# Will this change to a Trainium2 kernel pass its check?

The kernel runs 3 model parts in a row (dcn, ernie, nllbd) on the 8 cores of one Trainium2 chip. It is written with Tile and Bass and kept as a source tree under src/, which a build step joins into one file. The check builds it, runs it in the instruction-level simulator with the race detector on, and compares the outputs with a reference. The source before the change passes.

## The change

~~~diff
--- a/src/ernie/out.py
+++ b/src/ernie/out.py
@@ -1,4 +1,5 @@
 from src.common.matmul import accumulate
+from src.common.order import mark
 from src.common.shapes import BF16, F32, P
 def block(k, ex, b):
     nc, parts, mid, rows = k.nc, k.arena[f"ernie.d_all{b}"], k.arena[f"ernie.mid{b}"], k.arena[f"ernie.y{b}"]
@@ -7,7 +8,8 @@
     yT = k.tmp([P, 8, 2, 16], BF16, "yT")
     for odd in range(2):
         pick = lambda ap: ap.rearrange("p (c t two) -> p c t two", c=8, two=2)[:, :, :, odd]
-        nc.vector.tensor_add(yT[:, :, odd, :], pick(acc[:]), pick(mid[:]))
+        inst = nc.vector.tensor_add(yT[:, :, odd, :], pick(acc[:]), pick(mid[:]))
+    mark(k, f"out{b}", inst)
     yield
     ps = k.arena.bank("tp", [32, 8, P], BF16)
     for c in range(8):
--- a/src/ernie/plan.py
+++ b/src/ernie/plan.py
@@ -2,44 +2,48 @@
 from src.common.shapes import F32, P
 from src.common.stream import Load
 from src.ernie.config import BLOCKS, TOKENS
+START = ("nllbd.memory", "ernie.attn1", "tail1")
+ATTN = ("ernie.attn0", "ernie.attn1", "tail2")
+MIXED = ("ernie.attn0", "tail1", "tail2")
+MID = ("ernie.attn1", "tail2", "tail2")
+FFN = ("ernie.ffn0", "tail2", "tail3")
+OUT = ("ernie.ffn0", "tail3", "tail3")
 COLUMNS = [("ernie_g_a", 8), ("ernie_g_m", 8)]
 ROWS = []
 LOADS = [
-    Load("ernie.w_q", "ernie_w_q", (P, 8, 256), "dcn.cross1", "ernie.ffn0", after="c1"),
-    Load("ernie.w_k", "ernie_w_k", (P, 8, P), "dcn.cross1", "ernie.ffn0", after="c1"),
-    Load("ernie.w_v", "ernie_w_v", (P, 8, P), "dcn.cross1", "ernie.ffn0", after="c1"),
-    Load("ernie.w_o", "ernie_w_o", (P, 2, 1024), "dcn.cross1", "ernie.attn2", after="c1"),
-    Load("ernie.w_gate", "ernie_w_gate", (P, 8, 384), "ernie.attn0", "ernie.ffn2", after="qkv0"),
-    Load("ernie.w_up", "ernie_w_up", (P, 8, 384), "ernie.attn0", "ernie.ffn2", after="qkv0"),
-    Load("ernie.w_down", "ernie_w_down", (P, 3, 1024), "ernie.attn0", "ernie.ffn2", after="qkv0"),
+    Load("ernie.w_q", "ernie_w_q", (P, 8, 256), "dcn.cross1", "tail1", after="c1"),
+    Load("ernie.w_k", "ernie_w_k", (P, 8, P), "dcn.cross1", "tail1", after="c1"),
+    Load("ernie.w_v", "ernie_w_v", (P, 8, P), "dcn.cross1", "tail1", after="c1"),
+    Load("ernie.w_o", "ernie_w_o", (P, 2, 1024), "dcn.cross1", "tail2", after="c1"),
+    Load("ernie.w_gate", "ernie_w_gate", (P, 8, 384), "ernie.attn0", "tail3", after="qkv0"),
+    Load("ernie.w_up", "ernie_w_up", (P, 8, 384), "ernie.attn0", "tail3", after="qkv0"),
+    Load("ernie.w_down", "ernie_w_down", (P, 3, 1024), "ernie.attn0", "tail3", after="qkv0"),
 ]
-LAST = "ernie.out2"
-WOVEN = ("nllbd.memory", "ernie.attn0", "ernie.ffn0")
 BUFFERS = [b for load in LOADS for b in load.buffers()] + [
     Buf("ernie.angles", (P, 2, 6, 64), "start", "dcn.deep2"),
     *(Buf(f"ernie.angles{i}", (P, 6, 64, 2), "dcn.deep2", "dcn.deep2") for i in range(2)),
-    Buf("ernie.cos", (P, TOKENS), "dcn.deep2", "ernie.ffn0"),
-    Buf("ernie.sin", (P, TOKENS), "dcn.deep2", "ernie.ffn0"),
-    Buf("ernie.x", (P, 8, P), "dcn.hand", "ernie.mid2"),
-    Buf("ernie.kT", (P, TOKENS), "ernie.attn0", "ernie.attn2"),
-    Buf("ernie.v", (P, 6, P), "ernie.attn0", "ernie.attn2"),
+    Buf("ernie.cos", (P, TOKENS), "dcn.deep2", "tail1"),
+    Buf("ernie.sin", (P, TOKENS), "dcn.deep2", "tail1"),
+    Buf("ernie.x", (P, 8, P), "dcn.hand", "tail2"),
+    Buf("ernie.kT", (P, TOKENS), "nllbd.memory", "tail2"),
+    Buf("ernie.v", (P, 6, P), "nllbd.memory", "tail2"),
 ]
 for b in range(BLOCKS):
     BUFFERS += [
-        Buf(f"ernie.raw{b}", (P, 4, 256), WOVEN[b], WOVEN[b] if b == 2 else f"ernie.attn{b}"),
-        Buf(f"ernie.q{b}", (P, 2, 256), WOVEN[b], f"ernie.attn{b}"),
-        Buf(f"ernie.mix{b}", (P, 2, 256), f"ernie.attn{b}", f"ernie.attn{b}"),
-        *(Buf(f"ernie.probs{b}{h}", (P, 256 * b + 256), f"ernie.attn{b}", f"ernie.attn{b}") for h in range(2)),
-        *(Buf(f"ernie.probsT{b}{l}", (P, 2 * b + 2, 2, P), f"ernie.attn{b}", f"ernie.attn{b}") for l in range(2)),
-        Buf(f"ernie.in{b}", (P, 256), "dcn.hand", "ernie.ffn0"),
-        Buf(f"ernie.in_all{b}", (P, 8, 256), "dcn.hand", f"ernie.attn{b}"),
-        Buf(f"ernie.o_send{b}", (P, 8, 256), f"ernie.attn{b}", LAST if b else "ernie.ffn0"),
-        Buf(f"ernie.o_all{b}", (P, 8, 256), "dcn.hand", f"ernie.mid{b}"),
-        Buf(f"ernie.mid{b}", (P, 256), f"ernie.mid{b}", f"ernie.out{b}", F32),
-        Buf(f"ernie.h{b}", (P, 256), f"ernie.mid{b}", LAST),
-        Buf(f"ernie.h_all{b}", (P, 8, 256), "dcn.hand", f"ernie.ffn{b}"),
-        Buf(f"ernie.d_send{b}", (P, 8, 256), f"ernie.ffn{b}", LAST),
-        Buf(f"ernie.d_all{b}", (P, 8, 256), "dcn.hand", f"ernie.out{b}"),
-        Buf(f"ernie.y{b}", (32, 1024), f"ernie.out{b}", LAST),
+        Buf(f"ernie.in{b}", (P, 256), "dcn.hand", "ernie.attn1"),
+        Buf(f"ernie.in_all{b}", (P, 8, 256), "dcn.hand", START[b]),
+        Buf(f"ernie.raw{b}", (P, 4, 256), START[b], START[b]),
+        Buf(f"ernie.q{b}", (P, 2, 256), START[b], MIXED[b]),
+        *(Buf(f"ernie.probs{b}{h}", (P, 256 * b + 256), ATTN[b], MIXED[b]) for h in range(2)),
+        *(Buf(f"ernie.probsT{b}{l}", (P, 2 * b + 2, 2, P), ATTN[b], MIXED[b]) for l in range(2)),
+        Buf(f"ernie.mix{b}", (P, 2, 256), ATTN[b], MIXED[b]),
+        Buf(f"ernie.o_send{b}", (P, 8, 256), MIXED[b], FFN[b]),
+        Buf(f"ernie.o_all{b}", (P, 8, 256), "dcn.hand", MID[b]),
+        Buf(f"ernie.mid{b}", (P, 256), MID[b], OUT[b], F32),
+        Buf(f"ernie.h{b}", (P, 256), MID[b], "tail1" if b == 0 else "tail3"),
+        Buf(f"ernie.h_all{b}", (P, 8, 256), "dcn.hand", FFN[b]),
+        Buf(f"ernie.d_send{b}", (P, 8, 256), FFN[b], "tail2" if b == 0 else "tail3"),
+        Buf(f"ernie.d_all{b}", (P, 8, 256), "dcn.hand", OUT[b]),
+        Buf(f"ernie.y{b}", (32, 1024), OUT[b], "tail2" if b == 0 else "tail3"),
     ]
 
--- a/src/main.py
+++ b/src/main.py
@@ -19,7 +19,7 @@
 def tile_stack_dcn_ernie_nllbd_kernel(tc, ins, outs):
     last = ORDER[-1][-1]
     bufs = BUFFERS + consts.buffers(last)
-    bufs += Vectors.buffers("early", "start", "dcn.x", last) + Vectors.buffers("late", "ernie.attn1", "ernie.attn1", last)
+    bufs += Vectors.buffers("early", "start", "dcn.x", last) + Vectors.buffers("late", "ernie.attn1", "ernie.ffn0", last)
     with (
         tc.sbuf_pool(name="arena", bufs=1) as sbuf,
         tc.sbuf_pool(name="work", bufs=2) as work,
--- a/src/nllbd/flow.py
+++ b/src/nllbd/flow.py
@@ -1,18 +1,12 @@
 from src.nllbd import attn_out, cross_attn, ffn, out, self_attn
-def layer(k, ex, at):
-    at("nllbd.self")
+def layer(k, ex):
     yield from self_attn.mix(k, ex)
     yield
-    at("nllbd.self_out")
     yield from attn_out.add(k, ex, "o", "nllbd.mix_all", "nllbd.x", "nllbd.x1")
-    at("nllbd.cross")
     yield from cross_attn.mix(k, ex)
     yield
-    at("nllbd.cross_out")
     yield from attn_out.add(k, ex, "co", "nllbd.cmix_all", "nllbd.x1", "nllbd.x2")
-    at("nllbd.ffn")
     yield from ffn.partial(k, ex)
     yield
-    at("nllbd.out")
     yield from out.output(k, ex)
 
--- a/src/nllbd/plan.py
+++ b/src/nllbd/plan.py
@@ -8,38 +8,38 @@
 EARLY_COLUMNS = [("nllbd_b_ck", 1)]
 EARLY_ROWS = [[("nllbd_b_cv", 0)]]
 LOADS = [
-    Load("nllbd.mem", "nllbd_mem", (P, 3, 1024), "ernie.attn0", "ernie.attn0", after="qkv0"),
-    Load("nllbd.w_ck", "nllbd_w_ck", (P, 8, P), "ernie.attn0", "ernie.attn1", after="qkv0"),
-    Load("nllbd.w_cv", "nllbd_w_cv", (P, 8, P), "ernie.attn0", "ernie.attn1", after="qkv0"),
-    Load("nllbd.w_q", "nllbd_w_q", (P, 8, P), "ernie.attn0", "nllbd.self", after="qkv0"),
-    Load("nllbd.w_k", "nllbd_w_k", (P, 8, P), "ernie.attn0", "nllbd.self", after="qkv0"),
-    Load("nllbd.w_v", "nllbd_w_v", (P, 8, P), "ernie.attn0", "nllbd.self", after="qkv0"),
-    Load("nllbd.w_o", "nllbd_w_o", (P, 8, P), "ernie.attn0", "nllbd.self_out", after="qkv0"),
-    Load("nllbd.w_cq", "nllbd_w_cq", (P, 8, P), "ernie.attn0", "nllbd.cross", after="qkv0"),
-    Load("nllbd.w_co", "nllbd_w_co", (P, 8, P), "ernie.attn0", "nllbd.cross_out", after="qkv0"),
-    Load("nllbd.w_up", "nllbd_w_up", (P, 8, 512), "ernie.ffn0", "nllbd.ffn", after="ffn0"),
-    Load("nllbd.w_down", "nllbd_w_down", (P, 4, 1024), "ernie.ffn0", "nllbd.ffn", after="ffn0"),
+    Load("nllbd.mem", "nllbd_mem", (P, 3, 1024), "ernie.attn0", "ernie.ffn0", after="qkv0"),
+    Load("nllbd.w_ck", "nllbd_w_ck", (P, 8, P), "ernie.attn0", "ernie.ffn0", after="qkv0"),
+    Load("nllbd.w_cv", "nllbd_w_cv", (P, 8, P), "ernie.attn0", "ernie.ffn0", after="qkv0"),
+    Load("nllbd.w_q", "nllbd_w_q", (P, 8, P), "ernie.attn0", "tail2", after="qkv0"),
+    Load("nllbd.w_k", "nllbd_w_k", (P, 8, P), "ernie.attn0", "tail2", after="qkv0"),
+    Load("nllbd.w_v", "nllbd_w_v", (P, 8, P), "ernie.attn0", "tail2", after="qkv0"),
+    Load("nllbd.w_o", "nllbd_w_o", (P, 8, P), "ernie.attn0", "tail2", after="qkv0"),
+    Load("nllbd.w_cq", "nllbd_w_cq", (P, 8, P), "ernie.attn0", "tail3", after="qkv0"),
+    Load("nllbd.w_co", "nllbd_w_co", (P, 8, P), "ernie.attn0", "tail3", after="qkv0"),
+    Load("nllbd.w_up", "nllbd_w_up", (P, 8, 512), "ernie.out0", "tail3", after="out0"),
+    Load("nllbd.w_down", "nllbd_w_down", (P, 4, 1024), "ernie.out0", "tail3", after="out0"),
 ]
 BUFFERS = [b for load in LOADS for b in load.buffers()] + [
-    Buf("nllbd.memT", (P, 8, MEMORY), "nllbd.memory", "ernie.attn1"),
-    Buf("nllbd.kcT", (P, MEMORY), "nllbd.memory", "nllbd.cross"),
-    Buf("nllbd.vc", (P, 3, P), "nllbd.memory", "nllbd.cross"),
-    Buf("nllbd.x", (P, 1024), "dcn.hand", "nllbd.self_out"),
-    Buf("nllbd.q", (P, 2, N), "nllbd.memory", "nllbd.cross"),
-    Buf("nllbd.mix", (P, N), "nllbd.self", "nllbd.self_out"),
-    Buf("nllbd.mix_all", (P, 8, N), "dcn.hand", "nllbd.self_out"),
-    Buf("nllbd.o", (N, P), "nllbd.self_out", "nllbd.self_out"),
-    Buf("nllbd.o_all", (N, 8, P), "dcn.hand", "nllbd.self_out"),
-    Buf("nllbd.x1", (N, 1024), "nllbd.self_out", "nllbd.cross_out", F32),
-    Buf("nllbd.cmix", (P, N), "nllbd.cross", "nllbd.cross_out"),
-    Buf("nllbd.cmix_all", (P, 8, N), "dcn.hand", "nllbd.cross_out"),
-    Buf("nllbd.co", (N, P), "nllbd.cross_out", "nllbd.cross_out"),
-    Buf("nllbd.co_all", (N, 8, P), "dcn.hand", "nllbd.cross_out"),
-    Buf("nllbd.x2", (N, 1024), "nllbd.cross_out", "nllbd.out", F32),
-    Buf("nllbd.part", (N, 8, P), "nllbd.ffn", "nllbd.out"),
-    Buf("nllbd.part_all", (N, 8, P), "dcn.hand", "nllbd.out"),
-    Buf("nllbd.sum", (N, P), "nllbd.out", "nllbd.out", F32),
-    Buf("nllbd.sum_all", (N, 8, P), "dcn.hand", "nllbd.out", F32),
-    Buf("nllbd.y", (N, 1024), "nllbd.out", "nllbd.out"),
+    Buf("nllbd.memT", (P, 8, MEMORY), "ernie.attn1", "ernie.ffn0"),
+    Buf("nllbd.kcT", (P, MEMORY), "ernie.attn1", "tail3"),
+    Buf("nllbd.vc", (P, 3, P), "ernie.attn1", "tail3"),
+    Buf("nllbd.x", (P, 1024), "dcn.hand", "tail2"),
+    Buf("nllbd.q", (P, 2, N), "tail1", "tail3"),
+    Buf("nllbd.mix", (P, N), "tail1", "tail3"),
+    Buf("nllbd.mix_all", (P, 8, N), "dcn.hand", "tail2"),
+    Buf("nllbd.o", (N, P), "tail1", "tail3"),
+    Buf("nllbd.o_all", (N, 8, P), "dcn.hand", "tail2"),
+    Buf("nllbd.x1", (N, 1024), "tail1", "tail3", F32),
+    Buf("nllbd.cmix", (P, N), "tail2", "tail3"),
+    Buf("nllbd.cmix_all", (P, 8, N), "dcn.hand", "tail3"),
+    Buf("nllbd.co", (N, P), "tail2", "tail3"),
+    Buf("nllbd.co_all", (N, 8, P), "dcn.hand", "tail3"),
+    Buf("nllbd.x2", (N, 1024), "tail2", "tail3", F32),
+    Buf("nllbd.part", (N, 8, P), "tail3", "tail3"),
+    Buf("nllbd.part_all", (N, 8, P), "dcn.hand", "tail3"),
+    Buf("nllbd.sum", (N, P), "tail3", "tail3", F32),
+    Buf("nllbd.sum_all", (N, 8, P), "dcn.hand", "tail3", F32),
+    Buf("nllbd.y", (N, 1024), "tail3", "tail3"),
 ]
 
--- a/src/schedule.py
+++ b/src/schedule.py
@@ -11,10 +11,8 @@
 from src.nllbd import flow as nllbd
 from src.nllbd import memory
 ORDER = [
-    ("start", "dcn.x"), ("dcn.deep1",), ("dcn.deep2",), ("dcn.cross1",), ("dcn.out",), ("dcn.hand",), ("nllbd.memory",), ("ernie.attn0",),
-    ("ernie.attn1", "ernie.mid0"), ("ernie.ffn0", "ernie.mid1"),
-    ("ernie.attn2", "ernie.out0", "ernie.ffn1", "ernie.mid2", "ernie.out1", "ernie.ffn2", "ernie.out2", "nllbd.self", "nllbd.self_out",
-     "nllbd.cross", "nllbd.cross_out", "nllbd.ffn", "nllbd.out"),
+    ("start", "dcn.x"), ("dcn.deep1",), ("dcn.deep2",), ("dcn.cross1",), ("dcn.out",), ("dcn.hand",), ("nllbd.memory",),
+    ("ernie.attn0",), ("ernie.attn1",), ("ernie.ffn0", "ernie.out0"), ("tail1",), ("tail2",), ("tail3",),
 ]
 def _start(k):
     k.nc.scalar.preload_act_table_set("natural_log_exp_and_others")
@@ -66,23 +64,23 @@
         )
         _second_block(k, ex, w)
         _third_block(k, ex, w)
-        w.add(n=nllbd.layer(k, ex, at))
-        w.play("am am am aq aq A O")
+        w.add(n=nllbd.layer(k, ex))
+        w.play("A O")
         at("ernie.attn1")
         k.late.load(k.nc.sync)
-        w.play("q Q b m b M x b X b B T")
+        w.play("qq m xX Q mm bb f")
+        at("ernie.ffn0")
+        k.late.turn()
+        w.play("ff F M bbb pP")
+        at("ernie.out0")
         hand.gather(k, ex, 0)
-        k.late.turn()
-        w.play("f")
-        at("ernie.ffn0")
-        w.play("ff r fffF rr R y Y")
+        w.play("B T n rr n rr n R n cc n y n Y c n cc n C gg n")
         hand.gather(k, ex, 1)
-        w.play("pP")
+        w.play("u n u n U n gg n gg n zG n Z")
         hand.gather(k, ex, 2)
-        at("ernie.out0")
-        w.play("cc n g n c n n c n c n gg C n uu U g n g n n g n n G n Z n")
+        w.play("v n vv n v n s vv SV n")
         hand.gather(k, ex, 3)
-        w.play("s S n vv n v n v n vv V n h H N")
+        w.play("hH N")
         w.finish()
 def _second_block(k, ex, w):
     w.add(
~~~

## Review

The diff reorders the play strings in src/schedule.py and replaces the stage names in ORDER. This read is to find out what each letter of the weave runs, where the four hand.gather calls stand, and which waits and stages belong to each step.

~~~text
$ cat -n src/schedule.py | sed -n '1,80p'
1	from src.common import consts
2	from src.common.exchange import opened
3	from src.common.fibers import Weave, run
4	from src.common.shapes import BF16
5	from src.dcn import cross, deep, hand
6	from src.dcn import out as dcn_out
7	from src.dcn import x as dcn_x
8	from src.ernie import attention, attn_out, ffn, mid, qkv, rope
9	from src.ernie import out as ernie_out
10	from src.ernie.config import BLOCKS
11	from src.nllbd import flow as nllbd
12	from src.nllbd import memory
13	ORDER = [
14	    ("start", "dcn.x"), ("dcn.deep1",), ("dcn.deep2",), ("dcn.cross1",), ("dcn.out",), ("dcn.hand",), ("nllbd.memory",), ("ernie.attn0",),
15	    ("ernie.attn1", "ernie.mid0"), ("ernie.ffn0", "ernie.mid1"),
16	    ("ernie.attn2", "ernie.out0", "ernie.ffn1", "ernie.mid2", "ernie.out1", "ernie.ffn2", "ernie.out2", "nllbd.self", "nllbd.self_out",
17	     "nllbd.cross", "nllbd.cross_out", "nllbd.ffn", "nllbd.out"),
18	]
19	def _start(k):
20	    k.nc.scalar.preload_act_table_set("natural_log_exp_and_others")
21	    k.stream.advance("start")
22	    dcn_x.load_die(k)
23	    k.vec.load(k.nc.scalar)
24	    rope.load(k)
25	    k.stream.advance("dcn.x")
26	    consts.build(k)
27	    dcn_x.load_own(k)
28	def _dcn(k, at):
29	    received = [k.arena[f"dcn.{n}"][:] for n in ("z_all", "part_all0", "part_all1")]
30	    with opened(k, len(received), received, dies_only=True) as ex:
31	        dcn_x.turn_die(k)
32	        k.vec.turn()
33	        cross.first(k, ex)
34	        at("dcn.deep1")
35	        deep.first(k)
36	        dcn_x.turn_own(k)
37	        deep.second(k, ex)
38	        rope.tables(k)
39	        cross.begin(k)
40	        dcn_out.gain(k)
41	        run(cross.second(k))
42	        at("dcn.cross1")
43	        for half in range(2):
44	            deep.reduce(k, half)
45	        return dcn_out.output(k, cross.third(k))
46	def _received(k):
47	    names = ["nllbd.x"] + [f"nllbd.{n}_all" for n in ("mix", "o", "cmix", "co", "part", "sum")]
48	    names += [f"ernie.{n}_all{b}" for n in ("in", "o", "h", "d") for b in range(BLOCKS)]
49	    return [k.arena[n][:] for n in names] + [t[:, :] for t in (*k.y0_all, *k.y1_all)]
50	def _layers(k, at, ss):
51	    k.y0_all = [k.nc.dram_tensor(f"y0_all{j}", [256, 1024], BF16) for j in range(hand.PIECES)]
52	    k.y1_all = [k.nc.dram_tensor(f"y1_all{b}", [256, 1024], BF16) for b in range(BLOCKS)]
53	    at("dcn.hand")
54	    with opened(k, len(_received(k)), _received(k)) as ex:
55	        hand.send(k, ex, ss)
56	        at("nllbd.memory")
57	        run(qkv.block(k, 0))
58	        at("ernie.attn0")
59	        w = Weave(
60	            m=memory.keys_values(k),
61	            a=attention.block(k, 0),
62	            o=attn_out.block(k, ex, 0),
63	            x=mid.block(k, ex, 0),
64	            f=ffn.block(k, ex, 0),
65	            p=ernie_out.block(k, ex, 0),
66	        )
67	        _second_block(k, ex, w)
68	        _third_block(k, ex, w)
69	        w.add(n=nllbd.layer(k, ex, at))
70	        w.play("am am am aq aq A O")
71	        at("ernie.attn1")
72	        k.late.load(k.nc.sync)
73	        w.play("q Q b m b M x b X b B T")
74	        hand.gather(k, ex, 0)
75	        k.late.turn()
76	        w.play("f")
77	        at("ernie.ffn0")
78	        w.play("ff r fffF rr R y Y")
79	        hand.gather(k, ex, 1)
80	        w.play("pP")
~~~

The old play strings were shown up to line 80, with Weave from src/common/fibers.py and at() as the stage mark. The list of definitions and of stage, mark and wait uses across src/common should show which files hold Weave, mark, Stream.advance, and who uses the arena's stages.

~~~text
$ grep -rnE '^def |^class |^    def |mark\(|\bafter\b|advance\(|\.bank\(' src/common
src/common/fibers.py:1:class Weave:
src/common/fibers.py:2:    def __init__(self, **fibers):
src/common/fibers.py:4:    def add(self, **fibers):
src/common/fibers.py:7:    def play(self, pattern):
src/common/fibers.py:16:    def finish(self):
src/common/fibers.py:19:def run(*fibers):
src/common/arena.py:15:class Buf:
src/common/arena.py:22:    def size(self):
src/common/arena.py:24:def _slack(placed, lo, hi, first, last):
src/common/arena.py:33:def _place(bufs, at, limit, rest):
src/common/arena.py:46:def solve(bufs, order, limit=ARENA_BYTES, rounds=60):
src/common/arena.py:57:class Arena:
src/common/arena.py:58:    def __init__(self, sbuf, psum, bufs, order):
src/common/arena.py:63:    def __getitem__(self, name):
src/common/arena.py:68:    def bank(self, ring, shape, dtype):
src/common/stream.py:6:class Load:
src/common/stream.py:13:    after: str = ""
src/common/stream.py:15:    def buffers(self):
src/common/stream.py:18:class Weight:
src/common/stream.py:19:    def __init__(self, k, load):
src/common/stream.py:22:    def __getitem__(self, at):
src/common/stream.py:25:class Stream:
src/common/stream.py:26:    def __init__(self, k, loads):
src/common/stream.py:29:    def weight(self, name):
src/common/stream.py:31:    def advance(self, stage):
src/common/stream.py:35:    def _issue(self, load):
src/common/stream.py:44:            if load.after:
src/common/stream.py:45:                wait_for(k, section, load.after)
src/common/order.py:3:def mark(k, name, inst):
src/common/order.py:5:def wait_for(k, section, name):
src/common/order.py:6:    k.tc.add_manual_dep(section, k.marks[name].name, SYNC, reason=f"after {name}")
src/common/project.py:3:def opened(k, rows, biases):
src/common/project.py:4:    acc = [k.arena.bank("rows", [rows, 512], F32) for _ in HALVES]
src/common/project.py:9:def project(k, xT, w, rows, chunks, biases):
src/common/evac.py:1:def copy(k, dst, src):
src/common/consts.py:6:def buffers(last):
src/common/consts.py:16:def build(k):
src/common/vectors.py:4:class Vectors:
src/common/vectors.py:5:    def __init__(self, k, name, columns, rows):
src/common/vectors.py:16:    def buffers(name, first, turned, last):
(70 lines in all)
~~~

The rest of the schedule was not shown, after line 80. The question is what the letters q, b, B, M, X, r, R, y, Y, c, C, g, G, u, U, z, Z, s, S, v, V, h and H run.

~~~text
$ cat -n src/schedule.py | sed -n '80,140p'
80	        w.play("pP")
81	        hand.gather(k, ex, 2)
82	        at("ernie.out0")
83	        w.play("cc n g n c n n c n c n gg C n uu U g n g n n g n n G n Z n")
84	        hand.gather(k, ex, 3)
85	        w.play("s S n vv n v n v n vv V n h H N")
86	        w.finish()
87	def _second_block(k, ex, w):
88	    w.add(
89	        q=qkv.block(k, 1),
90	        b=attention.block(k, 1),
91	        t=attn_out.block(k, ex, 1),
92	        y=mid.block(k, ex, 1),
93	        g=ffn.block(k, ex, 1),
94	        s=ernie_out.block(k, ex, 1),
95	    )
96	def _third_block(k, ex, w):
97	    w.add(
98	        r=qkv.block(k, 2),
99	        c=attention.block(k, 2),
100	        u=attn_out.block(k, ex, 2),
101	        z=mid.block(k, ex, 2),
102	        v=ffn.block(k, ex, 2),
103	        h=ernie_out.block(k, ex, 2),
104	    )
105	def run_all(k):
106	    at = lambda stage: k.stream.advance(stage)
107	    with k.tc.manual_schedule():
108	        _start(k)
109	        _layers(k, at, _dcn(k, at))
~~~

Letters are fixed by lines 59-69 and 87-104: each letter names one generator, written small or capital. The next question is how src/common/arena.py places the buffers from first and last stage, and what orders two buffers sharing bytes.

~~~text
$ cat -n src/common/arena.py | sed -n '1,80p'
1	from dataclasses import dataclass
2	from src.common.shapes import BANK, BF16, nbytes
3	ARENA_BYTES = 176 * 1024
4	RESTS = (4, 3, 2, 1, 0)
5	RINGS = {
6	    "acc": (0, 1, 2, 3),
7	    "rows": (4, 5, 0, 1),
8	    "score": (0, 1, 2, 3),
9	    "wide": (0, 2),
10	    "dense": (4, 5),
11	    "tp": (6, 7),
12	    "aux": (6, 7),
13	}
14	@dataclass(frozen=True)
15	class Buf:
16	    name: str
17	    shape: tuple
18	    first: str
19	    last: str
20	    dtype: object = BF16
21	    @property
22	    def size(self):
23	        return -(-nbytes(self.shape, self.dtype) // 32) * 32
24	def _slack(placed, lo, hi, first, last):
25	    slack = 99
26	    for o, size, f, l in placed:
27	        if o < hi and lo < o + size:
28	            gap = max(first - l, f - last)
29	            if gap <= 0:
30	                return None
31	            slack = min(slack, gap)
32	    return slack
33	def _place(bufs, at, limit, rest):
34	    placed, out = [], {}
35	    for b in bufs:
36	        first, last = at[b.first], at[b.last]
37	        assert first <= last, b
38	        spots = []
39	        for o in sorted({0} | {o + size for o, size, _, _ in placed}):
40	            slack = _slack(placed, o, o + b.size, first, last)
41	            if slack is not None:
42	                spots.append((o + b.size > limit, -min(slack, rest), o))
43	        out[b.name] = min(spots)[2]
44	        placed.append((out[b.name], b.size, first, last))
45	    return out, max(bufs, key=lambda b: out[b.name] + b.size)
46	def solve(bufs, order, limit=ARENA_BYTES, rounds=60):
47	    at = {s: i for i, stages in enumerate(order) for s in stages}
48	    for rest in RESTS:
49	        todo = sorted(bufs, key=lambda b: (-b.size, at[b.first], b.name))
50	        for _ in range(rounds):
51	            out, top = _place(todo, at, limit, rest)
52	            if out[top.name] + top.size <= limit:
53	                return out
54	            todo.remove(top)
55	            todo.insert(0, top)
56	    raise AssertionError(f"the arena is too small: {top.name} ends at {out[top.name] + top.size}")
57	class Arena:
58	    def __init__(self, sbuf, psum, bufs, order):
59	        self.sbuf, self.psum = sbuf, psum
60	        self.bufs = {b.name: b for b in bufs}
61	        self.offsets = solve(bufs, order)
62	        self.tiles, self.turn = {}, {}
63	    def __getitem__(self, name):
64	        if name not in self.tiles:
65	            b = self.bufs[name]
66	            self.tiles[name] = self.sbuf.tile(list(b.shape), b.dtype, offset=self.offsets[name], name=name.replace(".", "_"))
67	        return self.tiles[name]
68	    def bank(self, ring, shape, dtype):
69	        i = self.turn[ring] = self.turn.get(ring, -1) + 1
70	        starts = RINGS[ring]
71	        return self.psum.tile(list(shape), dtype, offset=starts[i % len(starts)] * BANK, name=f"{ring}{i}")
~~~

The list did not show how played letters act. The question is what capital letters and the pattern do in Weave, and whether a wait of a pending fiber could block the following ones.

~~~text
$ cat -n src/common/fibers.py | sed -n '1,35p'
1	class Weave:
2	    def __init__(self, **fibers):
3	        self.fibers, self.done = fibers, set()
4	    def add(self, **fibers):
5	        assert not self.fibers.keys() & fibers.keys()
6	        self.fibers.update(fibers)
7	    def play(self, pattern):
8	        for letter in pattern.replace(" ", ""):
9	            name = letter.lower()
10	            assert name not in self.done, f"fiber {name} is over"
11	            if letter.isupper():
12	                run(self.fibers[name])
13	                self.done.add(name)
14	            elif next(self.fibers[name], self) is self:
15	                self.done.add(name)
16	    def finish(self):
17	        for name in self.fibers.keys() - self.done:
18	            assert next(self.fibers[name], self) is self, f"fiber {name} has steps left"
19	def run(*fibers):
20	    for fiber in fibers:
21	        for _ in fiber:
22	            pass
~~~

Arena lines 24-32 share bytes between buffers whose stage intervals are disjoint, and Weave lines 7-15 emit instructions in letter order. Hazard named: send sources such as ernie.in, ernie.o_send and ernie.h now end earlier, so their bytes may be reused. The question is what src/common/exchange.py waits for after a send.

~~~text
$ cat -n src/common/exchange.py | sed -n '1,80p'
1	from contextlib import contextmanager
2	import concourse.bass as bass
3	from concourse import mybir
4	from concourse.replica_groups import get_cc_xor_peer_info
5	from src.common.shapes import GROUP
6	GATHER = "R p f -> S p R f"
7	SCATTER = "R p S f -> S p R f"
8	DIE = 4
9	MASKS = (0x000F, 0x00F0, 0x0F00, 0xF000)
10	ARMS = 256
11	LATEST = 4
12	class Exchange:
13	    def __init__(self, k, cc):
14	        self.k, self.cc, self.free, self.reading = k, cc, list(cc.sems), []
15	    def _semaphores(self):
16	        self.settle(LATEST)
17	        return self.free.pop(0), self.free.pop(0)
18	    def settle(self, keep=0):
19	        while len(self.reading) > keep:
20	            sem, inc, src = self.reading.pop(0)
21	            self.cc.wait_inc(sem, inc, acquire_for_writing=[src], block_collective=True)
22	    def _send(self, dst, src, **how):
23	        sem, read = self._semaphores()
24	        inc = self.cc.remote_dma_broadcast_einops(dst, src, remote_sem=sem, local_sem=read, **how)
25	        self.reading.append((read, self.k.nc.gpsimd.remote_dma_broadcast_local_sem_inc, src))
26	        self.cc.wait_inc(sem, inc, acquire=[dst])
27	    def gather(self, dst, src, pattern=GATHER, **sizes):
28	        self._send(dst, src, repeat=pattern, **({"sizes": sizes} if sizes else {}))
29	    def scatter(self, dst, src, pattern=SCATTER, **sizes):
30	        self._send(dst, src, rearrange=pattern, **({"sizes": sizes} if sizes else {}))
31	    def _to_die(self, dst, part, src):
32	        sem, read = self._semaphores()
33	        for arm in self.k.tc.SwitchCoreId([mybir.EngineType.Pool], n=ARMS):
34	            me, transfers = arm.logical % DIE, []
35	            for mate in range(DIE):
36	                peer = get_cc_xor_peer_info(arm.logical, me ^ mate, node_id_4=arm.node_id_4)
37	                to = bass.Dst(dst[:, me, :], rid=peer.peer_routing_id, pnc=peer.peer_pid, write_sem=sem.sem)
38	                transfers.append(bass.RemoteDMATransfer(dma_engine_mask=MASKS[mate], src=part(mate), dst=to))
39	            self.cc.remote_dma_fused(transfers, local_sem=read)
40	        self.reading.append((read, 16, src[:]))
41	        self.cc.wait_inc(sem, 16, acquire=[dst[:]])
42	    def die_scatter(self, dst, src):
43	        self._to_die(dst, lambda mate: src[:, mate, :], src)
44	    def die_gather(self, dst, src):
45	        self._to_die(dst, lambda mate: src[:], src)
46	@contextmanager
47	def opened(k, transfers, outs, dies_only=False):
48	    with k.tc.collective(replica_groups=GROUP, sems=2 * transfers, shared_outs=outs, alternate_barrier_sems=dies_only) as cc:
49	        ex = Exchange(k, cc)
50	        yield ex
51	        ex.settle()
~~~

The exchange has to be matched with its callers. This grep is to list, over src/ernie, each send, gather and yield with its tile, so that the order of yields per fiber can be laid against the new play strings.

~~~text
$ grep -rnE 'ex\.|\byield\b|mark\(|def |k\.arena\[' src/ernie
src/ernie/rope.py:3:def load(k):
src/ernie/rope.py:5:        k.nc.scalar.dma_start(out=k.arena["ernie.angles"][:, i], in_=k.ins[name].rearrange("(b p) i -> p b i", p=P))
src/ernie/rope.py:6:def tables(k):
src/ernie/rope.py:8:        both = k.arena[f"ernie.angles{i}"]
src/ernie/rope.py:9:        k.nc.vector.tensor_copy(both[:], k.arena["ernie.angles"][:, i].unsqueeze(3).to_broadcast([P, 6, 64, 2]))
src/ernie/rope.py:11:        k.nc.vector.tensor_copy(k.arena[name][:].rearrange("p (b t) -> p b t", b=6), ps[:])
src/ernie/rope.py:12:def turn(k, out, raw, ps, b):
src/ernie/rope.py:15:    cos = k.arena["ernie.cos"][:, at].unsqueeze(1).to_broadcast([P, n, 256])
src/ernie/rope.py:16:    sin = k.arena["ernie.sin"][:, at].unsqueeze(1).to_broadcast([P, n, 256])
src/ernie/mid.py:5:def block(k, ex, b):
src/ernie/mid.py:6:    nc, ident, parts = k.nc, k.arena["ident"], k.arena[f"ernie.o_all{b}"]
src/ernie/mid.py:7:    mid, hT = k.arena[f"ernie.mid{b}"], k.arena[f"ernie.h{b}"]
src/ernie/mid.py:8:    x = k.arena["ernie.x"][:, :, 32 * (b + 1) : 32 * (b + 2)]
src/ernie/mid.py:18:    yield
src/ernie/mid.py:20:    accumulate(k, ss[:], [(k.arena["ones"][:], sq[:, 32 * c : 32 * (c + 1)]) for c in range(8)])
src/ernie/mid.py:24:    ex.gather(k.arena[f"ernie.h_all{b}"][:], hT[:])
src/ernie/attention.py:6:def _scores(k, q, l, tile):
src/ernie/attention.py:7:    n, kT = P * (tile + 1), k.arena["ernie.kT"]
src/ernie/attention.py:13:            k.nc.tensor.matmul(s[:, n - P : n], k.arena["ident"][:], k.arena["mask"][:], start=False, stop=True)
src/ernie/attention.py:15:def _turned(k, out, probs, total, tile, head):
src/ernie/attention.py:23:def block(k, b):
src/ernie/attention.py:24:    q, v, mixT = k.arena[f"ernie.q{b}"], k.arena["ernie.v"], k.arena[f"ernie.mix{b}"]
src/ernie/attention.py:25:    turned = [k.arena[f"ernie.probsT{b}{l}"] for l in range(2)]
src/ernie/attention.py:26:    def start(l):
src/ernie/attention.py:30:            probs = k.arena[f"ernie.probs{b}{head}"]
src/ernie/attention.py:33:    def turn(l, heads):
src/ernie/attention.py:36:    def mix(l):
src/ernie/attention.py:41:    yield
src/ernie/attention.py:43:    yield
src/ernie/attention.py:45:    yield
src/ernie/attention.py:47:    yield
src/ernie/attention.py:49:    yield
src/ernie/ffn.py:6:def _silu(k, gate):
src/ernie/ffn.py:15:def block(k, ex, b):
src/ernie/ffn.py:16:    h, send = k.arena[f"ernie.h_all{b}"], k.arena[f"ernie.d_send{b}"]
src/ernie/ffn.py:19:    def products(*parts):
src/ernie/ffn.py:25:    mark(k, f"ffn{b}", k.last)
src/ernie/ffn.py:26:    yield
src/ernie/ffn.py:30:    yield
src/ernie/ffn.py:34:    yield
(64 lines in all)
~~~

Exchange lines 15-25 release a send source only when a later send finds more than four in the reading list, or at close. Hazard: a source whose stage ends before its fifth following send. The question is which sends src/dcn/hand.py makes, with which sources, and what its gather waits for.

~~~text
$ cat -n src/dcn/hand.py | sed -n '1,60p'
1	from src.common.matmul import turn_chunks
2	from src.common.norms import inverse_root
3	from src.common.shapes import ALU, F32, P
4	from src.common.store import store_rows
5	from src.ernie.config import BLOCKS, EPS
6	PIECES = 4
7	def send(k, ex, ss):
8	    nc, y, scale = k.nc, k.arena["dcn.y"], k.tmp([P, 1], F32, "rstd")
9	    inverse_root(k, scale[:], ss[:, :1], 1.0 / 1024, EPS)
10	    hn = k.arena["dcn.normed"]
11	    nc.vector.tensor_scalar(out=hn[:], in0=y[:], scalar1=scale[:], scalar2=None, op0=ALU.mult)
12	    ps = turn_chunks(k, hn, P, 8)
13	    gain = k.vec.column("ernie_g_a").unsqueeze(2).to_broadcast([P, 8, 32])
14	    for b in range(BLOCKS):
15	        at = slice(32 * (b + 1), 32 * (b + 2))
16	        h = k.arena[f"ernie.in{b}"]
17	        nc.vector.tensor_mul(h[:].rearrange("p (c t) -> p c t", c=8), ps[:, :, at], gain)
18	        ex.gather(k.arena[f"ernie.in_all{b}"][:], h[:])
19	    ps = turn_chunks(k, y, P, 8)
20	    nc.scalar.copy(k.arena["ernie.x"][:], ps[:])
21	def gather(k, ex, j):
22	    ex.gather(k.y0_all[j][:, :], k.arena["dcn.y"][32 * j : 32 * (j + 1), :], "R q f -> S (R q) f")
23	    store_rows(k, k.outs[0], k.y0_all[j], j)
~~~

The ernie list was cut at 40 lines, so the sends of ernie.d_send and ernie.o_send were not shown, and it did not cover src/nllbd. This grep is to list every send over src and every yield in the ernie and nllbd generators.

~~~text
$ grep -rnE 'ex\.(gather|scatter|die|settle)|^ +(if .*)?yield|hand\.|^def (block|mix|add|partial|output|keys_values|layer)|Buf\("dcn\.' src
src/ernie/mid.py:5:def block(k, ex, b):
src/ernie/mid.py:18:    yield
src/ernie/mid.py:24:    ex.gather(k.arena[f"ernie.h_all{b}"][:], hT[:])
src/ernie/attention.py:23:def block(k, b):
src/ernie/attention.py:41:    yield
src/ernie/attention.py:43:    yield
src/ernie/attention.py:45:    yield
src/ernie/attention.py:47:    yield
src/ernie/attention.py:49:    yield
src/ernie/ffn.py:15:def block(k, ex, b):
src/ernie/ffn.py:26:    yield
src/ernie/ffn.py:30:    yield
src/ernie/ffn.py:34:    yield
src/ernie/ffn.py:43:            yield
src/ernie/ffn.py:44:    ex.scatter(k.arena[f"ernie.d_all{b}"][:], send[:])
src/ernie/attn_out.py:4:def block(k, ex, b):
src/ernie/attn_out.py:15:            yield
src/ernie/attn_out.py:16:    ex.scatter(k.arena[f"ernie.o_all{b}"][:], send[:])
src/ernie/qkv.py:6:def block(k, b):
src/ernie/qkv.py:18:        yield
src/ernie/qkv.py:23:        yield
src/ernie/out.py:3:def block(k, ex, b):
src/ernie/out.py:11:    yield
src/ernie/out.py:17:        ex.gather(k.arena["nllbd.x"][:], rows[16:32, :], "R (l i) f -> S (l R i) f", l=2, i=8)
src/ernie/out.py:18:    ex.gather(k.y1_all[b][:, :], rows[:], "R q f -> S (R q) f")
src/nllbd/cross_attn.py:5:def mix(k, ex):
src/nllbd/cross_attn.py:7:    yield from norm.turned(k, hT, k.arena["nllbd.x1"], "c")
src/nllbd/cross_attn.py:8:    yield
src/nllbd/cross_attn.py:10:    yield
src/nllbd/cross_attn.py:12:    yield from attend(k, k.arena["nllbd.cmix"], k.arena["nllbd.kcT"][:], [vc[:, r, :] for r in range(3)], P, causal=False)
src/nllbd/cross_attn.py:13:    ex.gather(k.arena["nllbd.cmix_all"][:], k.arena["nllbd.cmix"][:])
src/nllbd/norm.py:9:    yield
src/nllbd/flow.py:2:def layer(k, ex, at):
src/nllbd/flow.py:4:    yield from self_attn.mix(k, ex)
src/nllbd/flow.py:5:    yield
src/nllbd/flow.py:7:    yield from attn_out.add(k, ex, "o", "nllbd.mix_all", "nllbd.x", "nllbd.x1")
src/nllbd/flow.py:9:    yield from cross_attn.mix(k, ex)
src/nllbd/flow.py:10:    yield
src/nllbd/flow.py:12:    yield from attn_out.add(k, ex, "co", "nllbd.cmix_all", "nllbd.x1", "nllbd.x2")
src/nllbd/flow.py:14:    yield from ffn.partial(k, ex)
(99 lines in all)
~~~

src/dcn/hand.py line 22 reads dcn.y for every piece, and the new strings move pieces 1-3 behind the tail starts. Hazard: dcn.y bytes reused before piece 3. The question is dcn.y's stage interval, plus other buffers outside the diff naming stages, and the last-stage rule of vectors and consts.

~~~text
$ grep -rnE 'dcn\.y"|Buf\([^)]*\)?.*(ernie|tail|nllbd\.(self|cross|ffn|out|memory)|last|turned)|"dcn\.hand"|Buf\("dcn.normed' src
src/ernie/plan.py:19:    Buf("ernie.angles", (P, 2, 6, 64), "start", "dcn.deep2"),
src/ernie/plan.py:20:    *(Buf(f"ernie.angles{i}", (P, 6, 64, 2), "dcn.deep2", "dcn.deep2") for i in range(2)),
src/ernie/plan.py:21:    Buf("ernie.cos", (P, TOKENS), "dcn.deep2", "ernie.ffn0"),
src/ernie/plan.py:22:    Buf("ernie.sin", (P, TOKENS), "dcn.deep2", "ernie.ffn0"),
src/ernie/plan.py:23:    Buf("ernie.x", (P, 8, P), "dcn.hand", "ernie.mid2"),
src/ernie/plan.py:24:    Buf("ernie.kT", (P, TOKENS), "ernie.attn0", "ernie.attn2"),
src/ernie/plan.py:25:    Buf("ernie.v", (P, 6, P), "ernie.attn0", "ernie.attn2"),
src/ernie/plan.py:29:        Buf(f"ernie.raw{b}", (P, 4, 256), WOVEN[b], WOVEN[b] if b == 2 else f"ernie.attn{b}"),
src/ernie/plan.py:30:        Buf(f"ernie.q{b}", (P, 2, 256), WOVEN[b], f"ernie.attn{b}"),
src/ernie/plan.py:31:        Buf(f"ernie.mix{b}", (P, 2, 256), f"ernie.attn{b}", f"ernie.attn{b}"),
src/ernie/plan.py:32:        *(Buf(f"ernie.probs{b}{h}", (P, 256 * b + 256), f"ernie.attn{b}", f"ernie.attn{b}") for h in range(2)),
src/ernie/plan.py:33:        *(Buf(f"ernie.probsT{b}{l}", (P, 2 * b + 2, 2, P), f"ernie.attn{b}", f"ernie.attn{b}") for l in range(2)),
src/ernie/plan.py:34:        Buf(f"ernie.in{b}", (P, 256), "dcn.hand", "ernie.ffn0"),
src/ernie/plan.py:35:        Buf(f"ernie.in_all{b}", (P, 8, 256), "dcn.hand", f"ernie.attn{b}"),
src/ernie/plan.py:36:        Buf(f"ernie.o_send{b}", (P, 8, 256), f"ernie.attn{b}", LAST if b else "ernie.ffn0"),
src/ernie/plan.py:37:        Buf(f"ernie.o_all{b}", (P, 8, 256), "dcn.hand", f"ernie.mid{b}"),
src/ernie/plan.py:38:        Buf(f"ernie.mid{b}", (P, 256), f"ernie.mid{b}", f"ernie.out{b}", F32),
src/ernie/plan.py:39:        Buf(f"ernie.h{b}", (P, 256), f"ernie.mid{b}", LAST),
src/ernie/plan.py:40:        Buf(f"ernie.h_all{b}", (P, 8, 256), "dcn.hand", f"ernie.ffn{b}"),
src/ernie/plan.py:41:        Buf(f"ernie.d_send{b}", (P, 8, 256), f"ernie.ffn{b}", LAST),
src/ernie/plan.py:42:        Buf(f"ernie.d_all{b}", (P, 8, 256), "dcn.hand", f"ernie.out{b}"),
src/ernie/plan.py:43:        Buf(f"ernie.y{b}", (32, 1024), f"ernie.out{b}", LAST),
src/nllbd/plan.py:24:    Buf("nllbd.memT", (P, 8, MEMORY), "nllbd.memory", "ernie.attn1"),
src/nllbd/plan.py:25:    Buf("nllbd.kcT", (P, MEMORY), "nllbd.memory", "nllbd.cross"),
src/nllbd/plan.py:26:    Buf("nllbd.vc", (P, 3, P), "nllbd.memory", "nllbd.cross"),
src/nllbd/plan.py:27:    Buf("nllbd.x", (P, 1024), "dcn.hand", "nllbd.self_out"),
src/nllbd/plan.py:28:    Buf("nllbd.q", (P, 2, N), "nllbd.memory", "nllbd.cross"),
src/nllbd/plan.py:29:    Buf("nllbd.mix", (P, N), "nllbd.self", "nllbd.self_out"),
src/nllbd/plan.py:30:    Buf("nllbd.mix_all", (P, 8, N), "dcn.hand", "nllbd.self_out"),
src/nllbd/plan.py:31:    Buf("nllbd.o", (N, P), "nllbd.self_out", "nllbd.self_out"),
src/nllbd/plan.py:32:    Buf("nllbd.o_all", (N, 8, P), "dcn.hand", "nllbd.self_out"),
src/nllbd/plan.py:33:    Buf("nllbd.x1", (N, 1024), "nllbd.self_out", "nllbd.cross_out", F32),
src/nllbd/plan.py:34:    Buf("nllbd.cmix", (P, N), "nllbd.cross", "nllbd.cross_out"),
src/nllbd/plan.py:35:    Buf("nllbd.cmix_all", (P, 8, N), "dcn.hand", "nllbd.cross_out"),
src/nllbd/plan.py:36:    Buf("nllbd.co", (N, P), "nllbd.cross_out", "nllbd.cross_out"),
src/nllbd/plan.py:37:    Buf("nllbd.co_all", (N, 8, P), "dcn.hand", "nllbd.cross_out"),
src/nllbd/plan.py:38:    Buf("nllbd.x2", (N, 1024), "nllbd.cross_out", "nllbd.out", F32),
src/nllbd/plan.py:39:    Buf("nllbd.part", (N, 8, P), "nllbd.ffn", "nllbd.out"),
src/nllbd/plan.py:40:    Buf("nllbd.part_all", (N, 8, P), "dcn.hand", "nllbd.out"),
src/nllbd/plan.py:41:    Buf("nllbd.sum", (N, P), "nllbd.out", "nllbd.out", F32),
(60 lines in all)
~~~

The grep was cut before src/dcn, so dcn.y's interval was not shown; it listed the intervals of most Ernie and NLLB buffers. The same question goes to src/dcn/plan.py, the DCN counterpart of the two plan files in the diff: which stage ends dcn.y and which other DCN buffers end inside the renamed ORDER.

~~~text
$ cat -n src/dcn/plan.py | sed -n '1,60p'
1	from src.common.arena import Buf
2	from src.common.shapes import F32, P
3	from src.common.stream import Load
4	COLUMNS = [("dcn_b_c0", 2), ("dcn_b_d1", 4), ("dcn_b_d2", 8)]
5	ROWS = [[("dcn_b_c1", 0)], [("dcn_b_c2", 0)], [("dcn_b_d3", 0)], [("dcn_b_n", 0)], [("dcn_g_n", 0)]]
6	LOADS = [
7	    Load("dcn.w_c0", "dcn_w_c0", (P, 8, 256), "start", "dcn.deep1"),
8	    Load("dcn.w_d1", "dcn_w_d1", (P, 8, 512), "dcn.x", "dcn.deep1", parts=2),
9	    Load("dcn.w_d2", "dcn_w_d2", (P, 4, 1024), "dcn.x", "dcn.deep2"),
10	    Load("dcn.w_c1", "dcn_w_c1", (P, 8, 1024), "dcn.x", "dcn.cross1", parts=2),
11	    Load("dcn.w_c2", "dcn_w_c2", (P, 8, 1024), "dcn.deep1", "dcn.out", parts=2, after="z"),
12	    Load("dcn.w_d3", "dcn_w_d3", (P, 8, 1024), "dcn.deep1", "dcn.out", parts=2),
13	]
14	BUFFERS = [b for load in LOADS for b in load.buffers()] + [
15	    Buf("dcn.x", (P, 1024), "start", "dcn.out"),
16	    Buf("dcn.xT", (P, 8, P), "start", "dcn.cross1"),
17	    Buf("dcn.z", (P, 4, 256), "dcn.deep1", "dcn.out"),
18	    Buf("dcn.z_all", (P, 4, 256), "start", "dcn.cross1"),
19	    *(Buf(f"dcn.x_die{b}", (P, 1024), "start", "dcn.x") for b in range(4)),
20	    Buf("dcn.xT_die", (P, 8, 512), "dcn.x", "dcn.deep1"),
21	    Buf("dcn.h1T", (P, 4, 512), "dcn.deep1", "dcn.deep2"),
22	    Buf("dcn.part0", (P, 4, 512), "dcn.deep2", "dcn.out"),
23	    Buf("dcn.part1", (P, 4, 512), "dcn.deep2", "dcn.out"),
24	    Buf("dcn.part_all0", (P, 4, 512), "start", "dcn.out"),
25	    Buf("dcn.part_all1", (P, 4, 512), "start", "dcn.out"),
26	    Buf("dcn.h2T", (P, 8, P), "dcn.out", "dcn.out"),
27	    Buf("dcn.x1", (P, 1024), "dcn.cross1", "dcn.cross1", F32),
28	    Buf("dcn.x2", (P, 1024), "dcn.cross1", "dcn.out", F32),
29	    Buf("dcn.x3", (P, 1024), "dcn.out", "dcn.out", F32),
30	    Buf("dcn.gain", (P, 1024), "dcn.cross1", "dcn.out"),
31	    Buf("dcn.x1T", (P, 8, P), "dcn.cross1", "dcn.cross1"),
32	    Buf("dcn.normed", (P, 1024), "dcn.hand", "dcn.hand"),
33	    Buf("dcn.sum", (P, 512), "dcn.out", "dcn.out", F32),
34	    *(Buf(f"dcn.c1{n}", (P, 512), "dcn.cross1", "dcn.cross1", F32) for n in range(2)),
35	    *(Buf(f"dcn.c2{n}", (P, 512), "dcn.out", "dcn.out", F32) for n in range(2)),
36	    *(Buf(f"dcn.x2b{n}", (P, 512), "dcn.cross1", "dcn.cross1") for n in range(2)),
37	    *(Buf(f"dcn.x2T{n}", (P, 4, P), "dcn.cross1", "dcn.cross1") for n in range(2)),
38	    *(Buf(f"dcn.xn{n}", (P, 512), "dcn.out", "dcn.out", F32) for n in range(2)),
39	    Buf("dcn.junk", (P, 512), "dcn.out", "dcn.out"),
40	    Buf("dcn.y", (P, 1024), "dcn.out", "ernie.out0"),
41	]
~~~

Line 40 ends dcn.y at ernie.out0, which the diff moves ahead of tail1, while hand.gather pieces 1-3 still read it. The question is what Tile documents for a tile at an explicit offset overlapping an older one that is read again: implicit release, wait or error.

~~~text
$ grep -rnE '[Oo]verlap.*(tile|releas|offset)|(tile|releas|offset).*overlap|after (it was |being )?releas|released tile|use.after.(free|release)|stale tile' docs
(library or docs, not printed)
~~~

Docs page 02-tile.md line 48 says that hand-placed tiles may overlap and that a tile's first write gets a wait on the tiles written earlier on its bytes. dcn.y ends at ernie.out0 while pieces 1-3 are gathered later. Actual offsets were not computed, so an overlap is likely but open. What does the check give?

## Verdict

1. The change splits the long last stage into tail1-tail3 and groups ernie.out0 with ernie.ffn0, just before tail1. It also delays hand.gather 1, 2 and 3 behind steps of blocks 1 and 2 and of the NLLB layer.
2. src/dcn/hand.py:22 reads dcn.y for each piece, and src/dcn/plan.py:40 ends dcn.y at ernie.out0. Before, ernie.out0 lay in the last group, so no buffer could start in a later group and take those bytes under arena.py:24-32. Now gap 1 to tail1 is positive, so tail1-tail3 buffers may take the 2048 bytes per partition while pieces 1-3 are unread.
3. exchange.py:15-21 releases a source only when a later send finds more than four in the list, or at close. The release of dcn.y after piece 3 therefore stands late on Pool.
4. Tile adds a wait before the first write of an overlapping tile (02-tile.md:48, end unread). A tail buffer over dcn.y would likely wait for piece 3 and its release, while Pool stands at an earlier send that needs data derived from that buffer. That is a cycle.
5. Open: the offsets from solve were not computed, so that a tail buffer lies on dcn.y is only likely. Arena.py:40-44 accepts gap 1.
6. Open: the other shortened sources were not counted against their fifth following send, and out0 as a load mark was not worked through. The dcn.y cycle weighs most.

Forecast: deadlock.

## The check

~~~text
tile_stack_dcn_ernie_nllbd.py: 45 modules, 1248 lines
E   concourse.bass_interp.DeadlockException: Deadlock detected!
E   Tile ernie_y0_2035 (needed by I-2057, InstTensorCopy from src/ernie/out.py:17) is waiting for a slot of tag 'offset=6656 bytes=2048 bufs=1 align_bytes=32' of pool 'arena' (bufs=1); live tiles on the bytes of that tag's free slots: ernie_in2_1421.
E   Tile dense24_2111 (needed by I-2112, InstMatmult from src/common/matmul.py:5) is waiting for a slot of tag 'offset=8192 bytes=2048 bufs=1 align_bytes=32' of pool 'banks' (bufs=1); all of that tag's slots are held by dense22_2097.
E   If the tiles on a line above must be live at the same time, raise bufs= for their tag or give some of them another tag.
E   If tiles on the same bytes must be live at the same time, give one of them other bytes, for example with offset= or a larger ring window.
Core 0 deadlocked waiting for tile slot ernie_y0_2035 (space=SB, bytes=262144, tag=Some("offset=6656 bytes=2048 bufs=1 align_bytes=32_arena_95")) in I-2057
Core 0 deadlocked waiting for tile slot dense24_2111 (space=PSUM, bytes=262144, tag=Some("offset=8192 bytes=2048 bufs=1 align_bytes=32_banks_101")) in I-2112
(cores stuck: [0]; every core's waits and its program are in check.log)
1 failed
~~~

## Finding the cause

The forecast mode came out, but the message names ernie.y0, with its slot at offset 6656, over ernie.in2, which is live on bytes of that slot, not dcn.y. This grep is to show the waits and tile events that check.log holds for ernie_in2, ernie_y0 and dcn_y.

~~~text
$ grep -rnE 'Tile ernie_|ernie_in[012]_|dcn_y_|waiting|live tiles' check.log
2:Core 0, ins I-2059, InstRemoteDMABroadcastHostgenTriggerAnt from src/common/exchange.py:24 deadlocked waiting for instruction I-2057, InstTensorCopy from src/ernie/out.py:17 to complete in instruction I-2059
3:Core 0, ins I-2060, InstRemoteWaitInc from src/common/exchange.py:26 deadlocked waiting for instruction I-2059, InstRemoteDMABroadcastHostgenTriggerAnt from src/common/exchange.py:24 to complete in instruction I-2060
4:Core 0, ins I-2061, InstRemoteWaitInc from src/common/exchange.py:21 deadlocked waiting for instruction I-2060, InstRemoteWaitInc from src/common/exchange.py:26 to start in instruction I-2061
5:Core 0, ins I-2062, InstRemoteDMABroadcastHostgenTriggerAnt from src/common/exchange.py:24 deadlocked waiting for instruction I-2057, InstTensorCopy from src/ernie/out.py:17 to complete in instruction I-2062
6:Core 0, ins I-2062, InstRemoteDMABroadcastHostgenTriggerAnt from src/common/exchange.py:24 deadlocked waiting for instruction I-2061, InstRemoteWaitInc from src/common/exchange.py:21 to start in instruction I-2062
7:Core 0, ins I-2063, InstRemoteWaitInc from src/common/exchange.py:26 deadlocked waiting for instruction I-2062, InstRemoteDMABroadcastHostgenTriggerAnt from src/common/exchange.py:24 to complete in instruction I-2063
8:Core 0, ins I-2064, InstDMACopy from src/ernie/out.py:27 deadlocked waiting for instruction I-2063, InstRemoteWaitInc from src/common/exchange.py:26 to complete in instruction I-2064
9:Core 0, ins I-2064, InstDMACopy from src/ernie/out.py:27 deadlocked waiting for instruction I-2062, InstRemoteDMABroadcastHostgenTriggerAnt from src/common/exchange.py:24 to complete in instruction I-2064
10:Core 0, ins I-2065, InstDMACopy from src/ernie/out.py:27 deadlocked waiting for instruction I-2063, InstRemoteWaitInc from src/common/exchange.py:26 to complete in instruction I-2065
11:Core 0, ins I-2065, InstDMACopy from src/ernie/out.py:27 deadlocked waiting for instruction I-2062, InstRemoteDMABroadcastHostgenTriggerAnt from src/common/exchange.py:24 to complete in instruction I-2065
12:Core 0, ins I-2065, InstDMACopy from src/ernie/out.py:27 deadlocked waiting for instruction I-2064, InstDMACopy from src/ernie/out.py:27 to start in instruction I-2065
13:Core 0, ins I-2066, InstDMACopy from src/ernie/out.py:27 deadlocked waiting for instruction I-2063, InstRemoteWaitInc from src/common/exchange.py:26 to complete in instruction I-2066
14:Core 0, ins I-2066, InstDMACopy from src/ernie/out.py:27 deadlocked waiting for instruction I-2062, InstRemoteDMABroadcastHostgenTriggerAnt from src/common/exchange.py:24 to complete in instruction I-2066
15:Core 0, ins I-2066, InstDMACopy from src/ernie/out.py:27 deadlocked waiting for instruction I-2065, InstDMACopy from src/ernie/out.py:27 to start in instruction I-2066
16:Core 0, ins I-2067, InstDMACopy from src/ernie/out.py:27 deadlocked waiting for instruction I-2063, InstRemoteWaitInc from src/common/exchange.py:26 to complete in instruction I-2067
[cut]
~~~

Lines 2-6 of check.log show the chain: the sends of out.py wait for the copy into ernie.y0, and the settle wait I-2061 stands behind the first of them on the same queue. This read of src/ernie/out.py is to show how many sends the block makes and after which yield.

~~~text
$ cat -n src/ernie/out.py | sed -n '1,30p'
1	from src.common.matmul import accumulate
2	from src.common.order import mark
3	from src.common.shapes import BF16, F32, P
4	def block(k, ex, b):
5	    nc, parts, mid, rows = k.nc, k.arena[f"ernie.d_all{b}"], k.arena[f"ernie.mid{b}"], k.arena[f"ernie.y{b}"]
6	    acc = k.arena.bank("aux", [P, 256], F32)
7	    accumulate(k, acc[:], [(k.arena["ident"][:], parts[:, r, :]) for r in range(8)])
8	    yT = k.tmp([P, 8, 2, 16], BF16, "yT")
9	    for odd in range(2):
10	        pick = lambda ap: ap.rearrange("p (c t two) -> p c t two", c=8, two=2)[:, :, :, odd]
11	        inst = nc.vector.tensor_add(yT[:, :, odd, :], pick(acc[:]), pick(mid[:]))
12	    mark(k, f"out{b}", inst)
13	    yield
14	    ps = k.arena.bank("tp", [32, 8, P], BF16)
15	    for c in range(8):
16	        nc.tensor.transpose(ps[:, c, :], yT[:, c].rearrange("p o t -> p (o t)"), k.arena["ident"][:])
17	    nc.scalar.copy(rows[:], ps[:].rearrange("q c f -> q (c f)"))
18	    if b == 0:
19	        ex.gather(k.arena["nllbd.x"][:], rows[16:32, :], "R (l i) f -> S (l R i) f", l=2, i=8)
20	    ex.gather(k.y1_all[b][:, :], rows[:], "R q f -> S (R q) f")
21	    _store(k, b)
22	def _store(k, b):
23	    dst = k.outs[1][256 * b : 256 * (b + 1), :].rearrange("(l r i odd) f -> odd l r i f", l=2, r=8, odd=2)
24	    src = k.y1_all[b][:, :].rearrange("(r odd l i) f -> odd l r i f", r=8, odd=2, l=2)
25	    for odd in range(2):
26	        for l in range(2):
27	            k.nc.sync.dma_start(out=dst[odd, l], in_=src[odd, l])
~~~

The block sends nllbd.x (line 19) and y1_all0 (line 20), both after the copy on line 17 into ernie.y0. Sends before them are ernie.in0, in1, in2, o_send0, h0 and d_send0, six in all. The question is whether the longer life of ernie.in alone cures the cycle, with dcn.y left as it is.

Tile ernie.y0 waits for its slot at offset 6656, on whose bytes ernie.in2 is still live. Ernie.in2 is the third send of the exchange (hand.py:18). Exchange.settle(4), before a send, releases the source five sends back, so in2 is released before the eighth send. Sends four to eight are o_send0, h0, d_send0, then nllbd.x and y1_all0 (out.py:19-20). The seventh needs the copy on out.py:17 into ernie.y0, which waits for in2, whose settle wait I-2061 stands on the queue behind I-2059 and I-2060 of that seventh send. The changed line of src/ernie/plan.py that ends ernie.in{b} at ernie.attn1, where it was ernie.ffn0, let the solver put y0, which starts at ernie.ffn0, on those bytes.

~~~diff
--- a/src/ernie/plan.py
+++ b/src/ernie/plan.py
@@ -30,7 +30,7 @@
 ]
 for b in range(BLOCKS):
     BUFFERS += [
-        Buf(f"ernie.in{b}", (P, 256), "dcn.hand", "ernie.attn1"),
+        Buf(f"ernie.in{b}", (P, 256), "dcn.hand", "ernie.ffn0"),
         Buf(f"ernie.in_all{b}", (P, 8, 256), "dcn.hand", START[b]),
         Buf(f"ernie.raw{b}", (P, 4, 256), START[b], START[b]),
         Buf(f"ernie.q{b}", (P, 2, 256), START[b], MIXED[b]),
~~~

The cycle at I-2057 and ernie_y0 goes away, since y0 and in2 then share a stage and no bytes. The check likely passes; the open risk is dcn.y, ended at ernie.out0 while pieces 1-3 read it in the tails, should a tail buffer land on its bytes.

~~~text
tile_stack_dcn_ernie_nllbd.py: 45 modules, 1248 lines
E   concourse.bass_interp.DeadlockException: Deadlock detected!
E   Tile ernie_raw2_2132 (needed by I-2151, InstTensorCopy from src/ernie/qkv.py:16) is waiting for a slot of tag 'offset=12800 bytes=2048 bufs=1 align_bytes=32' of pool 'arena' (bufs=1); all of that tag's slots are held by dcn_y_1335.
E   If the tiles on a line above must be live at the same time, raise bufs= for their tag or give some of them another tag.
E   If tiles on the same bytes must be live at the same time, give one of them other bytes, for example with offset= or a larger ring window.
Core 0 deadlocked waiting for tile slot ernie_raw2_2132 (space=SB, bytes=262144, tag=Some("offset=12800 bytes=2048 bufs=1 align_bytes=32_arena_95")) in I-2151
(cores stuck: [0]; every core's waits and its program are in check.log)
1 failed
~~~

The first cycle is gone: the run no longer names ernie.in2 or ernie.y0. It now names ernie.raw2, whose 2048 bytes at offset 12800 dcn.y still holds, the hazard left open in the trace. The question is whether ending dcn.y with the last tail stage fits the arena and clears this wait.

The message names ernie.raw2 at offset 12800, needed by the copy at qkv.py:16 and held by dcn.y. The changed ORDER puts ernie.out0 beside ernie.ffn0, before tail1, where raw2 starts (START[2] in src/ernie/plan.py). src/dcn/plan.py:40 still ends dcn.y at ernie.out0, so arena.py:24-32 finds a gap of 1 and allows the same bytes. But hand.gather 1, 2 and 3 read dcn.y after steps of fiber r, the qkv of block 2, and exchange.py:18-21 releases its source only after further sends or at close. So raw2 waits for reads that stand behind it in the program. Before the change, ernie.out0 was in the last group of ORDER and nothing could start after dcn.y.

~~~diff
--- a/src/dcn/plan.py
+++ b/src/dcn/plan.py
@@ -37,6 +37,6 @@
     *(Buf(f"dcn.x2T{n}", (P, 4, P), "dcn.cross1", "dcn.cross1") for n in range(2)),
     *(Buf(f"dcn.xn{n}", (P, 512), "dcn.out", "dcn.out", F32) for n in range(2)),
     Buf("dcn.junk", (P, 512), "dcn.out", "dcn.out"),
-    Buf("dcn.y", (P, 1024), "dcn.out", "ernie.out0"),
+    Buf("dcn.y", (P, 1024), "dcn.out", "tail3"),
 ]
 
~~~

The wait of ernie.raw2 on dcn.y goes away, because no buffer starts after tail3. The check likely passes. The remaining risks are an arena that no longer fits in 176 KiB and a cycle on another send source that ends early.

~~~text
tile_stack_dcn_ernie_nllbd.py: 45 modules, 1248 lines
Relative error of output 0 in the simulator: 3.261e-03
Relative error of output 1 in the simulator: 4.745e-03
Relative error of output 2 in the simulator: 5.923e-03
1 passed
~~~

The fix was run again with one part left out at a time (lines of the changed kernel):
- src/dcn/plan.py:40: needed; without it: E   concourse.bass_interp.DeadlockException: Deadlock detected!
- src/ernie/plan.py:33: needed; without it: E   concourse.bass_interp.DeadlockException: Deadlock detected!

## Why

The changed plan ended ernie.in at ernie.attn1 and started ernie.y0 at ernie.ffn0, so y0 took bytes where ernie.in2 was live. The new strings put only six sends before those of out.py; the copy into y0 waited for in2, whose settle wait I-2061 stood behind a send that needed the copy. With ernie.in restored, ernie.raw2 waited for dcn.y: ORDER now had ernie.out0 before tail1, while hand.gather 1-3 read dcn.y after steps of raw2's fiber. Leaving out either edit brought a deadlock back; with both, the check passed.

The first try left dcn.y ending at ernie.out0 as a mere risk; raw2 did lie on its bytes.

In these runs the build deadlocked when ernie.y0 or ernie.raw2 waited for bytes of a send source still in use, and held with ernie.in planned through ernie.ffn0 and dcn.y through the last ORDER group.

Read before the verdict: src/schedule.py:1-80, src/schedule.py:80-140, src/common/arena.py:1-80, src/common/fibers.py:1-35, src/common/exchange.py:1-80, src/dcn/hand.py:1-60, src/dcn/plan.py:1-60.
